# Will this change to a Trainium2 kernel pass its check?

The kernel runs 3 model parts in a row (gemma1b, dsv2, olmo1) on the 8 cores of one Trainium2 chip. It is written with Tile and Bass and kept as a source tree under src/, which a build step joins into one file. The check builds it, runs it in the instruction-level simulator with the race detector on, and compares the outputs with a reference. The source before the change passes.

## The change

~~~diff
--- a/src/common/exchange.py
+++ b/src/common/exchange.py
@@ -21,10 +21,10 @@
     phys = logical_to_physical_core_id(arm.logical - arm.logical % 8 + rank, arm.node_id_4)
     to = PhysicalAddress.from_phys(phys, node_id=arm.node_id_4)
     return to.pnc, to.rid, get_dma_mask_from_physical(int(arm) % 128, phys)
-def to_rank0(tc, every, mine):
+def to_rank0(tc, every, mine, stream):
     nc = tc.nc
     nc.sync.dma_start(every[0], mine)
-    with tc.collective(replica_groups=CHIP, shared_outs=[every[:]], sems=1, stream="rows") as cc:
+    with tc.collective(replica_groups=CHIP, shared_outs=[every[:]], sems=1, stream=stream) as cc:
         (arrived,) = cc.sems
         for arm in tc.SwitchCoreId(engines=[mybir.EngineType.Pool], n=128):
             rank = arm.logical % 8
--- a/src/common/stream.py
+++ b/src/common/stream.py
@@ -22,8 +22,8 @@
     def run(self, batches):
         for loads in batches:
             self.batch(*loads)
-def columns(tensor, source, count, dst=None):
+def pieces(tensor, source, cuts, dst=None):
     dst = tensor[:] if dst is None else dst
-    step = source.shape[2] // count
-    return [(tensor, source[:, :, at : at + step], dst[:, :, at : at + step]) for at in range(0, source.shape[2], step)]
+    edges = [0, *cuts, source.shape[1]]
+    return [(tensor, source[:, a:z, :], dst[:, a:z, :]) for a, z in zip(edges, edges[1:])]
 
--- a/src/dsv2/ffn.py
+++ b/src/dsv2/ffn.py
@@ -25,9 +25,9 @@
 def first(env, m):
     nc, b = env.nc, env.banks
     with env.lanes.section("dsv2.ffn", [m.hall2, m.gate, m.up, m.down, m.act, m.hida, m.hidb, m.parta, *b[:7]]) as s:
-        nc.gpsimd.memset(m.hida[:, 5, :], 0.0)
-        clear = s.pool.up(nc.gpsimd.memset(m.hidb[:, 5, :], 0.0))
-        nc.vector.wait_ge(s.pool.sem, clear)
+        nc.vector.memset(m.hida[:, 5, :], 0.0)
+        clear = s.dve.up(nc.vector.memset(m.hidb[:, 5, :], 0.0))
+        nc.vector.wait_ge(s.dve.sem, clear)
         ready = _lift(nc, s, m, b[0:3], TILES_ROWS, m.hida, 0, FIRST, env.stream.tick)
         nc.scalar.preload_act_table_set(LOG_EXP)
         _lower(nc, s, m, b[3:7], range(TILES), m.hida, m.parta, ready, 8 * FIRST)
--- a/src/dsv2/layer.py
+++ b/src/dsv2/layer.py
@@ -1,8 +1,8 @@
-from src.common.stream import columns
+from src.common.stream import pieces
 def rows(env, name):
     return env.ins["dsv2_" + name].rearrange("(k p) n -> p k n", p=128)
 def attention_loads(env, m):
-    return [[(w, rows(env, name))] for w, name in ((m.wkv, "w_kv"), (m.wq, "w_q"), (m.lift, "w_lift"), (m.wo, "w_o"))]
+    return {name: [(w, rows(env, name))] for w, name in ((m.wkv, "w_kv"), (m.wq, "w_q"), (m.lift, "w_lift"), (m.wo, "w_o"))}
 def pack(env, m):
     nc = env.nc
     with env.lanes.section("dsv2.pack", [m.wq, m.wkv, m.wqr, m.wkr]) as s:
@@ -12,10 +12,8 @@
         s.pool.up(nc.gpsimd.tensor_copy(m.wqr[:].rearrange("p k (h e) -> p k h e", h=2), q))
 def lift_loads(env, m):
     body = lambda t: t[:, : 16 * 684].rearrange("p (k n) -> p k n", k=16)
-    return [[(m.gate, rows(env, "w_gate"), body(m.gate))], columns(m.up, rows(env, "w_up"), 2, body(m.up))]
+    return [*pieces(m.gate, rows(env, "w_gate"), (4, 8, 12), body(m.gate)), (m.up, rows(env, "w_up"), body(m.up))]
 def lower_loads(env, m):
     down = env.ins["dsv2_w_down"]
-    body = down[:640, :].rearrange("(k p) n -> p k n", p=128)
-    parts = [*columns(m.down, body, 4, m.down[:, :5, :]), (m.down, down[640:, :], m.down[:44, 5, :])]
-    return [parts[:2], parts[2:]]
+    return [(m.down, down[:640, :].rearrange("(k p) n -> p k n", p=128), m.down[:, :5, :]), (m.down, down[640:, :], m.down[:44, 5, :])]
 
--- a/src/dsv2/output.py
+++ b/src/dsv2/output.py
@@ -7,6 +7,6 @@
     with lanes.section("dsv2.rows", [m.y1t, c.ident, m.nat, b[4], b[5]]) as s:
         leave.rows(nc, s, b[4:6], c.ident, lambda k: m.y1t[:, k, :], OWN, TILES, m.nat)
     every = nc.dram_tensor("y1_all", [8, OWN, WIDTH], BF16)
-    to_rank0(tc, every, m.nat[:OWN, :])
+    to_rank0(tc, every, m.nat[:OWN, :], "y1")
     return every, lambda: nc.sync.dma_start(out.rearrange("(j c) d -> c j d", c=8), every[:, :, :])
 
--- a/src/dsv2/plan.py
+++ b/src/dsv2/plan.py
@@ -37,7 +37,7 @@
     "hall2": (A + 3328, [128, 8, 16, 32], BF16),
     "act": (A + 34560, [128, 3, 208], F32),
     "hida": (A + 19744, [128, 6, 48], BF16),
-    "hidb": (A + 20736, [128, 6, 208], BF16),
+    "hidb": (A, [128, 6, 208], BF16),
     "parta": (A + 23232, [128, 8, 16, 6], BF16),
     "sumsa": (A + 24768, [128, 8, 16, 6], BF16),
     "partb": (A + 37920, [128, 8, 16, 26], BF16),
--- a/src/gemma1b/layer.py
+++ b/src/gemma1b/layer.py
@@ -1,12 +1,10 @@
-from src.common.stream import columns
 from src.gemma1b.config import HIDDEN_TILES
 def rows(env, name):
     return env.ins["gemma1b_" + name].rearrange("(k p) n -> p k n", p=128)
 def attention_loads(env, m):
     return [[(w, rows(env, name))] for w, name in ((m.wk, "w_k"), (m.wv, "w_v"), (m.wq, "w_q"), (m.wo, "w_o"))]
 def lift_loads(env, m):
-    up = columns(m.up, rows(env, "w_up"), 2)
-    return [[(m.gate, rows(env, "w_gate"))], [up[0]], [up[1]]]
+    return [[(m.gate, rows(env, "w_gate"))], [(m.up, rows(env, "w_up"))]]
 def lower_loads(env, m):
     down = env.ins["gemma1b_w_down"]
     full = len(HIDDEN_TILES) - 1
--- a/src/gemma1b/output.py
+++ b/src/gemma1b/output.py
@@ -2,11 +2,12 @@
 from src.common.arena import BF16
 from src.common.exchange import to_rank0
 from src.gemma1b.config import OWN, TILES, WIDTH
-def run(env, m, out):
-    tc, nc, lanes, c, b = env.tc, env.nc, env.lanes, env.c, env.banks
-    with lanes.section("gemma.rows", [c.y0t, c.ident, m.nat, b[4], b[5]]) as s:
-        leave.rows(nc, s, b[4:6], c.ident, lambda k: c.y0t[:, k, :], OWN, TILES, m.nat)
-    every = nc.dram_tensor("y0_all", [8, OWN, WIDTH], BF16)
-    to_rank0(tc, every, m.nat[:OWN, :])
-    return lambda: nc.sync.dma_start(out.rearrange("(j c) d -> c j d", c=8), every[:, :, :])
+def rows(env, m):
+    c, b = env.c, env.banks
+    with env.lanes.section("gemma.rows", [c.y0t, c.ident, m.nat, b[4], b[5]]) as s:
+        leave.rows(env.nc, s, b[4:6], c.ident, lambda k: c.y0t[:, k, :], OWN, TILES, m.nat)
+def send(env, m, out):
+    every = env.nc.dram_tensor("y0_all", [8, OWN, WIDTH], BF16)
+    to_rank0(env.tc, every, m.nat[:OWN, :], "y0")
+    return lambda: env.nc.sync.dma_start(out.rearrange("(j c) d -> c j d", c=8), every[:, :, :])
 
--- a/src/gemma1b/queries.py
+++ b/src/gemma1b/queries.py
@@ -9,6 +9,8 @@
         for part in range(2):
             for k in range(TILES):
                 last = nc.tensor.matmul(b[5 + part][:, :Q], m.wq[:, k, 128 * part : 128 * part + 128], m.hq[:, :, k, :], start=k == 0, stop=k == TILES - 1)
+                if part + k == 0:
+                    env.stream.tick()
             ready.append(s.pe.up(last))
         lo, hi = b[5][:, :Q], b[6][:, :Q]
         view = lambda ap: ap.rearrange("p (c t) -> p c t", c=8)
--- a/src/olmo1/layer.py
+++ b/src/olmo1/layer.py
@@ -1,11 +1,11 @@
 def loads(env, m):
     rows = lambda name: env.ins["olmo1_" + name].rearrange("(k p) n -> p k n", p=128)
     cache = lambda name: env.ins["olmo1_" + name].rearrange("b h s e -> s (b h) e")
-    wo = rows("w_o")
-    return [[load] for load in (
-        (m.k, cache("k_past")),
-        (m.wq, rows("w_q")), (m.wk, rows("w_k")), (m.wv, rows("w_v")),
-        (m.v, cache("v_past")),
-        (m.wo0, wo[:, 0:8, :]), (m.wo1, wo[:, 8:16, :]),
-    )]
+    k, wo = cache("k_past"), rows("w_o")
+    return {
+        "k0": [(m.k, k[:, :48, :], m.k[:, :48, :])], "k1": [(m.k, k[:, 48:, :], m.k[:, 48:, :])],
+        "qkv": [(m.wq, rows("w_q")), (m.wk, rows("w_k")), (m.wv, rows("w_v"))],
+        "v": [(m.v, cache("v_past"))],
+        "wo": [(m.wo0, wo[:, 0:8, :]), (m.wo1, wo[:, 8:16, :])],
+    }
 
--- a/src/schedule.py
+++ b/src/schedule.py
@@ -41,24 +41,26 @@
     o = env.arena.lay("olmo", o_plan.TABLE)
     t = setup.place(nc, env.arena)
     with tc.manual_schedule():
-        gemma_attention(env, g, t)
-        more = gemma_ffn(env, g, d)
-        dsv2_attention(env, d, g, more)
-        store0 = dsv2_out(env, d, g, o, outs)
+        gemma_attention(env, g, d, t)
+        gemma_ffn(env, g, d)
+        dsv2_attention(env, d, g)
+        dsv2_out(env, d, g, o)
         d_ffn.first(env, d)
         env.stream.gate()
-        env.stream.run(o_layer.loads(env, o)[2:])
-        y1, store1 = tail(env, d, o, outs)
+        more = o_layer.loads(env, o)
+        env.stream.batch(*more["k1"])
+        env.stream.batch(*more["qkv"])
+        store0, y1, store1 = tail(env, g, d, o, outs, more)
         o_output.clear(env, o)
         on_rank0(tc, lambda: (store0(), o_output.residual(env, o, y1), store1()))
         o_output.finish(env, o, outs[2])
-def gemma_attention(env, g, t):
-    nc, tc = env.nc, env.tc
+def gemma_attention(env, g, d, t):
+    nc, tc, stream = env.nc, env.tc, env.stream
     setup.load_first(nc, env.ins, env.c, t)
     pid = nc.sync.partition_id()
     g_entry.load(nc, env.ins, g, pid)
     setup.load_own(nc, env.ins, env.c, t, pid)
-    env.stream.run(g_layer.attention_loads(env, g))
+    stream.run(g_layer.attention_loads(env, g))
     nc.scalar.preload_act_table_set(LOG_EXP)
     with Round(tc, [g.hq[:], g.kvall[:], g.ysums[:], g.hall[:]]) as r:
         setup.fill_first(nc, env.lanes, env.arena, env.c, t)
@@ -69,27 +71,31 @@
         setup.load_rest(nc, env.ins, env.c, t)
         setup.mask(nc, env.lanes, env.c, t)
         g_queries.run(env, g)
-        env.stream.gate()
-        env.stream.run(g_layer.lift_loads(env, g))
+        stream.gate()
+        stream.run(g_layer.lift_loads(env, g))
         g_scores.run(env, g)
         g_mix.run(env, g)
         r.scatter(2, g.yhead[:])
         g_attn_out.run(env, g)
-        env.stream.gate()
-        env.stream.run(g_layer.lower_loads(env, g))
+        stream.gate()
+        more = d_layer.attention_loads(env, d)
+        stream.batch(*more["w_o"], *more["w_lift"])
         r.gather(3, g.h2[:])
         setup.fill_rest(nc, env.lanes, env.arena, env.c, t)
 def gemma_ffn(env, g, d):
+    stream = env.stream
     g_ffn.lift(env, g)
-    env.stream.gate()
-    env.stream.run(d_layer.attention_loads(env, d))
+    stream.gate()
+    stream.run(g_layer.lower_loads(env, g))
+    more = d_layer.attention_loads(env, d)
+    stream.batch(*more["w_kv"])
+    stream.batch(*more["w_q"])
     d_ffn.prepare(env, d)
-    first, *more = d_layer.lift_loads(env, d)
-    env.stream.batch(*first)
+    stream.batch(d_layer.lift_loads(env, d)[0])
     g_ffn.lower(env, g)
-    return more
-def dsv2_attention(env, d, g, more):
-    nc, tc = env.nc, env.tc
+def dsv2_attention(env, d, g):
+    nc, tc, stream = env.nc, env.tc, env.stream
+    more = d_layer.lift_loads(env, d)
     with Round(tc, [g.sumsa[:], d.hall[:], d.latall[:]]) as r:
         r.scatter(0, g.parta[:])
         d_layer.pack(env, d)
@@ -97,8 +103,8 @@
         g_ffn.lift_piece(env, g, 0, 4)
         nc.scalar.preload_act_table_set(LOG_EXP)
         g_fold.run(env, g, second=False)
-        env.stream.gate()
-        env.stream.run(more)
+        stream.gate()
+        stream.batch(*more[1:3])
         d_entry.run(env, d)
         r.gather(1, d.h[:])
         d_latent.run(env, d)
@@ -107,26 +113,25 @@
         g_ffn.lift_piece(env, g, 4, 7)
         nc.scalar.preload_act_table_set(LOG_EXP)
         d_queries.run(env, d)
-        env.stream.gate()
+        stream.gate()
+        stream.batch(*more[3:])
         d_ffn.prepare_lower(env, d)
-        env.stream.run(d_layer.lower_loads(env, d))
+        stream.batch(*d_layer.lower_loads(env, d))
         d_keys.run(env, d)
     d_scores.run(env, d)
     d_mix.run(env, d)
-def dsv2_out(env, d, g, o, outs):
+def dsv2_out(env, d, g, o):
     with Round(env.tc, [d.sums[:], d.hall2[:], g.sumsb[:]]) as r:
         r.scatter(0, d.part[:])
-        env.stream.run(o_layer.loads(env, o)[:1])
         g_ffn.lower_piece(env, g, 0, 9)
         r.scatter(2, g.partb[:])
         d_attn_out.run(env, d)
         env.stream.gate()
-        env.stream.run(o_layer.loads(env, o)[1:2])
+        env.stream.batch(*o_layer.loads(env, o)["k0"])
         r.gather(1, d.h[:])
         o_cache.run(env, o, 0, 48)
         g_fold.run(env, g, second=True)
-    return g_output.run(env, g, outs[0])
-def tail(env, d, o, outs):
+def tail(env, g, d, o, outs, more):
     nc, tc = env.nc, env.tc
     with Round(tc, [d.sumsa[:], o.hall[:], o.mixall[:], d.sumsb[:]]) as r:
         r.scatter(0, d.parta[:])
@@ -134,8 +139,12 @@
         d_ffn.lift_piece(env, d, 0, 2)
         nc.scalar.preload_act_table_set(LOG_EXP)
         d_fold.run(env, d, second=False)
+        env.stream.gate()
+        env.stream.batch(*more["v"])
+        env.stream.batch(*more["wo"])
         o_entry.run(env, o, d.y1t)
         r.gather(1, o.h[:])
+        g_output.rows(env, g)
         nc.scalar.preload_act_table_set(SILU)
         d_ffn.lift_piece(env, d, 2, 6)
         nc.scalar.preload_act_table_set(LOG_EXP)
@@ -148,5 +157,6 @@
         r.gather(2, o.mix[:])
         d_fold.run(env, d, second=True)
         o_output.project(env, o)
-    return d_output.run(env, d, outs[1])
+    store0 = g_output.send(env, g, outs[0])
+    return store0, *d_output.run(env, d, outs[1])
 
~~~

## Review

The diff moves dsv2's hidb from A + 20736 to A in src/dsv2/plan.py and changes its clear from Pool to DVE. Which tiles of dsv2 lie at A up to the end of hidb, and what is A in this table?

~~~text
$ cat -n src/dsv2/plan.py | sed -n '1,75p'
1	from src.common.arena import BF16, F32, WEIGHT as W, WORK as A
2	TABLE = {
3	    "wkv": (W + 69312, [128, 16, 576], BF16),
4	    "wq": (W + 87744, [128, 16, 384], BF16),
5	    "wqr": (W + 100032, [128, 16, 128], BF16),
6	    "lift": (W + 104128, [128, 4, 512], BF16),
7	    "wo": (W + 108224, [128, 2, 2048], BF16),
8	    "gate": (W + 116416, [128, 11040], BF16),
9	    "up": (W, [128, 11040], BF16),
10	    "down": (W + 22080, [128, 6, 2048], BF16),
11	    "wkr": (A + 25152, [128, 16, 128], BF16),
12	    "hall": (W + 138496, [128, 8, 16, 32], BF16),
13	    "xg": (A + 13280, [128, 16, 32], F32),
14	    "sq": (A + 15328, [128, 16, 32], BF16),
15	    "lv": (A + 13280, [128, 4, 256], BF16),
16	    "h": (A + 16352, [128, 16, 32], BF16),
17	    "rs": (A + 17376, [128, 32], F32),
18	    "lat": (A + 17504, [128, 5, 32], BF16),
19	    "latg": (A + 17824, [128, 4, 32], F32),
20	    "lsq": (A + 18336, [128, 4, 32], BF16),
21	    "lrs": (A + 18592, [128, 32], F32),
22	    "mix": (A + 18720, [128, 2, 256], BF16),
23	    "latall": (A + 29920, [128, 8, 5, 32], BF16),
24	    "q": (A + 32480, [128, 3, 256], BF16),
25	    "kn": (A + 34016, [128, 2, 256], BF16),
26	    "kr": (A + 35040, [128, 2, 256], BF16),
27	    "v": (A + 36064, [128, 2, 256], BF16),
28	    "t": (A + 47008, [128, 2, 256], F32),
29	    "sm": (W + 146688, [128, 4, 256], F32),
30	    "st": (A + 53888, [128, 16], F32),
31	    "p": (W + 138496, [128, 4, 256], F32),
32	    "pn": (W + 142592, [128, 4, 256], BF16),
33	    "pt": (W + 144640, [128, 2, 2, 256], BF16),
34	    "part": (A + 37088, [128, 8, 16, 32], BF16),
35	    "sums": (A + 22848, [128, 8, 16, 32], BF16),
36	    "x1": (A + 32480, [128, 16, 32], F32),
37	    "hall2": (A + 3328, [128, 8, 16, 32], BF16),
38	    "act": (A + 34560, [128, 3, 208], F32),
39	    "hida": (A + 19744, [128, 6, 48], BF16),
40	    "hidb": (A + 20736, [128, 6, 208], BF16),
41	    "parta": (A + 23232, [128, 8, 16, 6], BF16),
42	    "sumsa": (A + 24768, [128, 8, 16, 6], BF16),
43	    "partb": (A + 37920, [128, 8, 16, 26], BF16),
44	    "sumsb": (A + 44576, [128, 8, 16, 26], BF16),
45	    "y1t": (A + 51232, [128, 16, 32], BF16),
46	    "nat": (A + 26304, [128, 2048], BF16),
47	}
~~~

In that table hidb now spans A to A + 2496 (6 x 208 x 2 bytes), and no other dsv2 tile starts below A + 3328. The diff also keeps gemma's nat alive longer, since g_output.rows fills it and g_output.send reads it later. Which gemma tiles, nat included, lie at A to A + 2496, and where is nat?

~~~text
$ cat -n src/gemma1b/plan.py | sed -n '1,60p'
1	from src.common.arena import BF16, F32, WEIGHT as W, WORK as A
2	TABLE = {
3	    "wk": (W, [128, 9, 256], BF16),
4	    "wv": (W + 4608, [128, 9, 256], BF16),
5	    "wq": (W + 9216, [128, 9, 256], BF16),
6	    "wo": (W + 13824, [128, 2, 1152], BF16),
7	    "gate": (W + 22080, [128, 9, 864], BF16),
8	    "up": (W + 37632, [128, 9, 864], BF16),
9	    "down": (W + 53184, [128, 7, 1152], BF16),
10	    "xo": (A, [128, 1152], BF16),
11	    "xt": (A + 2304, [128, 9, 48], F32),
12	    "sq": (A + 4032, [128, 9, 48], BF16),
13	    "xg": (A + 4896, [128, 9, 48], F32),
14	    "rs": (A + 49600, [128, 48], F32),
15	    "kprod": (A + 6624, [128, 4, 48], F32),
16	    "ksq": (A + 7392, [128, 2, 48], BF16),
17	    "krs": (A + 7584, [128, 48], F32),
18	    "kvo": (A + 7776, [128, 4, 48], BF16),
19	    "kvall": (A + 8160, [128, 8, 4, 48], BF16),
20	    "hmine": (A + 11232, [128, 8, 9, 24], BF16),
21	    "hq": (A + 39712, [128, 8, 9, 24], BF16),
22	    "vt": (A + 47008, [128, 2, 384], BF16),
23	    "v": (A + 43168, [128, 3, 256], BF16),
24	    "qprod": (A + 15168, [128, 4, 192], F32),
25	    "qsq": (A + 18240, [128, 2, 192], BF16),
26	    "qrs": (A + 19008, [128, 192], F32),
27	    "qt": (A + 19776, [128, 2, 192], BF16),
28	    "sm": (A + 20544, [128, 2, 384], F32),
29	    "p": (A + 23616, [128, 2, 384], F32),
30	    "pn": (A + 26688, [128, 2, 384], BF16),
31	    "pt": (A + 28224, [128, 3, 192], BF16),
32	    "st": (A + 29376, [128, 16], F32),
33	    "mix": (A + 29440, [128, 2, 192], BF16),
34	    "yhead": (A + 15168, [128, 8, 9, 24], BF16),
35	    "ysums": (A + 49792, [128, 8, 9, 24], BF16),
36	    "t": (A + 30208, [128, 9, 48], F32),
37	    "h2": (A + 31936, [128, 9, 48], BF16),
38	    "x1": (A + 45280, [128, 9, 48], F32),
39	    "hall": (A + 32800, [128, 8, 9, 48], BF16),
40	    "act": (A, [128, 3, 256], F32),
41	    "hida": (A + 3072, [128, 7, 256], BF16),
42	    "hidb": (A + 52096, [128, 7, 128], BF16),
43	    "parta": (A + 6912, [128, 8, 9, 32], BF16),
44	    "partb": (A, [128, 8, 9, 16], BF16),
45	    "sumsa": (A + 20544, [128, 8, 9, 32], BF16),
46	    "sumsb": (A + 49792, [128, 8, 9, 16], BF16),
47	    "fold": (A + 11520, [128, 9, 32], F32),
48	    "fsq": (A + 12672, [128, 9, 32], BF16),
49	    "nat": (A + 47008, [128, 1152], BF16),
50	}
~~~

Gemma's nat is A + 47008 to A + 49312, inside dsv2's sumsb at A + 44576 to A + 51232. Gemma's partb at A to A + 2304 lies under the new hidb. Two hazards: sumsb against nat, and hidb against partb's scatter. Where does the tail scatter into sumsb relative to the new rows and send points, in the source before the change?

~~~text
$ cat -n src/schedule.py | sed -n '92,155p'
92	    nc, tc = env.nc, env.tc
93	    with Round(tc, [g.sumsa[:], d.hall[:], d.latall[:]]) as r:
94	        r.scatter(0, g.parta[:])
95	        d_layer.pack(env, d)
96	        nc.scalar.preload_act_table_set(GELU)
97	        g_ffn.lift_piece(env, g, 0, 4)
98	        nc.scalar.preload_act_table_set(LOG_EXP)
99	        g_fold.run(env, g, second=False)
100	        env.stream.gate()
101	        env.stream.run(more)
102	        d_entry.run(env, d)
103	        r.gather(1, d.h[:])
104	        d_latent.run(env, d)
105	        r.gather(2, d.lat[:])
106	        nc.scalar.preload_act_table_set(GELU)
107	        g_ffn.lift_piece(env, g, 4, 7)
108	        nc.scalar.preload_act_table_set(LOG_EXP)
109	        d_queries.run(env, d)
110	        env.stream.gate()
111	        d_ffn.prepare_lower(env, d)
112	        env.stream.run(d_layer.lower_loads(env, d))
113	        d_keys.run(env, d)
114	    d_scores.run(env, d)
115	    d_mix.run(env, d)
116	def dsv2_out(env, d, g, o, outs):
117	    with Round(env.tc, [d.sums[:], d.hall2[:], g.sumsb[:]]) as r:
118	        r.scatter(0, d.part[:])
119	        env.stream.run(o_layer.loads(env, o)[:1])
120	        g_ffn.lower_piece(env, g, 0, 9)
121	        r.scatter(2, g.partb[:])
122	        d_attn_out.run(env, d)
123	        env.stream.gate()
124	        env.stream.run(o_layer.loads(env, o)[1:2])
125	        r.gather(1, d.h[:])
126	        o_cache.run(env, o, 0, 48)
127	        g_fold.run(env, g, second=True)
128	    return g_output.run(env, g, outs[0])
129	def tail(env, d, o, outs):
130	    nc, tc = env.nc, env.tc
131	    with Round(tc, [d.sumsa[:], o.hall[:], o.mixall[:], d.sumsb[:]]) as r:
132	        r.scatter(0, d.parta[:])
133	        nc.scalar.preload_act_table_set(SILU)
134	        d_ffn.lift_piece(env, d, 0, 2)
135	        nc.scalar.preload_act_table_set(LOG_EXP)
136	        d_fold.run(env, d, second=False)
137	        o_entry.run(env, o, d.y1t)
138	        r.gather(1, o.h[:])
139	        nc.scalar.preload_act_table_set(SILU)
140	        d_ffn.lift_piece(env, d, 2, 6)
141	        nc.scalar.preload_act_table_set(LOG_EXP)
142	        o_token.run(env, o)
143	        o_cache.run(env, o, 48, 96)
144	        d_ffn.lower_piece(env, d, 0, 16)
145	        r.scatter(3, d.partb[:])
146	        o_scores.run(env, o)
147	        o_mix.run(env, o)
148	        r.gather(2, o.mix[:])
149	        d_fold.run(env, d, second=True)
150	        o_output.project(env, o)
151	    return d_output.run(env, d, outs[1])
~~~

Lines 129 to 151 put r.scatter(3, d.partb[:]) at 145, after the diff's g_output.rows (below 138) and before g_output.send (below 150), so in source order the scatter into sumsb stands between nat's writer and its reader. What does Round make other cores wait for before they write a receiver's sumsb? The diff's to_rank0 is in src/common/exchange.py.

~~~text
$ cat -n src/common/exchange.py | sed -n '1,80p'
1	from concourse import mybir
2	from concourse.libnrt import get_dma_mask_from_physical, logical_to_physical_core_id, PhysicalAddress
3	CHIP = [list(range(8))]
4	class Round:
5	    def __init__(self, tc, into):
6	        self.tc, self.into = tc, into
7	    def __enter__(self):
8	        self.ctx = self.tc.collective(replica_groups=CHIP, shared_outs=self.into, sems=len(self.into))
9	        self.cc = self.ctx.__enter__()
10	        return self
11	    def __exit__(self, *exc):
12	        return self.ctx.__exit__(*exc)
13	    def _send(self, i, mine, **how):
14	        count = self.cc.remote_dma_broadcast_einops(self.into[i], mine, remote_sem=self.cc.sems[i], **how)
15	        self.cc.wait_inc(self.cc.sems[i], count, acquire=[self.into[i]])
16	    def gather(self, i, mine, pattern="R p n t -> S p R n t"):
17	        self._send(i, mine, repeat=pattern)
18	    def scatter(self, i, mine, pattern="R p S n t -> S p R n t"):
19	        self._send(i, mine, rearrange=pattern)
20	def _route(arm, rank):
21	    phys = logical_to_physical_core_id(arm.logical - arm.logical % 8 + rank, arm.node_id_4)
22	    to = PhysicalAddress.from_phys(phys, node_id=arm.node_id_4)
23	    return to.pnc, to.rid, get_dma_mask_from_physical(int(arm) % 128, phys)
24	def to_rank0(tc, every, mine):
25	    nc = tc.nc
26	    nc.sync.dma_start(every[0], mine)
27	    with tc.collective(replica_groups=CHIP, shared_outs=[every[:]], sems=1, stream="rows") as cc:
28	        (arrived,) = cc.sems
29	        for arm in tc.SwitchCoreId(engines=[mybir.EngineType.Pool], n=128):
30	            rank = arm.logical % 8
31	            if rank:
32	                pid, rid, mask = _route(arm, 0)
33	                cc.remote_dma(every[rank], mine, remote_sem=arrived, pid=pid, routing_id=rid, dma_engine_mask=mask)
34	            else:
35	                cc.wait_entry_barrier(synchronizes=[every[:]])
36	                phys = [logical_to_physical_core_id(arm.logical + r, arm.node_id_4) for r in range(8)]
37	                total = sum(get_dma_mask_from_physical(p, phys[0]).bit_count() for p in phys[1:])
38	                cc.wait_inc(arrived, total, acquire=[every[:]])
39	def on_rank0(tc, body):
40	    for arm in tc.SwitchCoreId(engines=[mybir.EngineType.SP], n=128):
41	        if arm.logical % 8 == 0:
42	            body()
~~~

Lines 14 to 19 show _send giving cc.wait_inc the semaphore cc.sems[i] and the receiving buffer in acquire=; nothing there names nat, and lines 24 to 38 read mine by nc.sync and cc.remote_dma outside lanes. The plans take their base offsets from src/common/arena.py. What do src/common/arena.py's lines do with the offsets, and do they track overlaps?

~~~text
$ grep -rnE . src/common/arena.py
1:from types import SimpleNamespace
2:from concourse import mybir
3:BF16, F32 = mybir.dt.bfloat16, mybir.dt.float32
4:CONST, WORK, WEIGHT, END = 0, 7936, 62016, 212800
5:class Arena:
6:    def __init__(self, nc, stack):
7:        self.nc = nc
8:        self.base = -(-nc.sbuf_base // 64) * 64
9:        self.slab = stack.enter_context(nc.sbuf_tensor("arena", [128, END // 4], F32, align_bytes=64))
10:        assert nc.sbuf_base - self.base >= END, (nc.sbuf_base, self.base)
11:        self.banks = [stack.enter_context(nc.psum_tensor(f"bank{i}", [128, 512], F32)) for i in range(8)]
12:    def lay(self, prefix, table):
13:        out = {}
14:        for name, (at, shape, dtype) in table.items():
15:            size = 2 if dtype == BF16 else 4
16:            for n in shape[1:]:
17:                size *= n
18:            assert at % 32 == 0 and at + size <= END, (prefix, name, at, size)
19:            out[name] = self.nc.alloc_sbuf_tensor_at(f"{prefix}_{name}", shape, dtype, offset=self.base + at)
20:        return SimpleNamespace(**out)
21:def half(bank):
22:    return bank[:, :].bitcast(BF16)
~~~

Arena line 19 places each table entry at a raw offset, and line 18 asserts only alignment and end, so nat and sumsb are two names for shared bytes with no overlap check there. Where does lib define data races, stale owners and shared_outs?

~~~text
$ grep -rnE 'shared_outs|[Dd]ata.?[Rr]ace|race_detect|RaceCond|class .*Race|stale|uninit' lib/concourse
(library or docs, not printed)
~~~

Among the lib hits, race_detector.pyi defines RaceCondition and SemaphoreRace; the hits did not show how shared bytes or owners are judged. The diff's sections list m.nat and m.hidb, so what does lanes.section do at entry and exit with its listed tensors?

~~~text
$ grep -rnE . src/common/lanes.py
grep: src/common/lanes.py: No such file or directory
~~~

The lanes question stays open, because no src/common/lanes.py exists. The names in the diff and in lines 131 to 149 still give the accesses. Where is section defined, and which lines over the whole of src name nat, sumsb, partb or hidb?

~~~text
$ grep -rnE 'def section|\.nat\b|\.sumsb\b|\.partb\b|\.hidb\b' src
src/gemma1b/output.py:7:    with lanes.section("gemma.rows", [c.y0t, c.ident, m.nat, b[4], b[5]]) as s:
src/gemma1b/output.py:8:        leave.rows(nc, s, b[4:6], c.ident, lambda k: c.y0t[:, k, :], OWN, TILES, m.nat)
src/gemma1b/output.py:10:    to_rank0(tc, every, m.nat[:OWN, :])
src/gemma1b/fold.py:8:    sums = m.sumsb if second else m.sumsa
src/gemma1b/ffn.py:33:    with lanes.section("gemma.lift", [m.hall, m.gate, m.up, m.act, m.hidb, *b[: min(3, last - first)]]) as s:
src/gemma1b/ffn.py:34:        _lift(nc, s, m, b[0:3], TILES_ROWS[first:last], m.hidb, FIRST, OWN)
src/gemma1b/ffn.py:37:    with lanes.section("gemma.lower", [m.hidb, m.down, m.partb, *b[3 : 3 + min(3, last - first)]]) as s:
src/gemma1b/ffn.py:38:        _lower(nc, s, m, b[3:6], range(first, last), m.hidb, m.partb, (), 8 * (OWN - FIRST))
src/schedule.py:117:    with Round(env.tc, [d.sums[:], d.hall2[:], g.sumsb[:]]) as r:
src/schedule.py:121:        r.scatter(2, g.partb[:])
src/schedule.py:131:    with Round(tc, [d.sumsa[:], o.hall[:], o.mixall[:], d.sumsb[:]]) as r:
src/schedule.py:145:        r.scatter(3, d.partb[:])
src/common/order.py:34:    def section(self, name, uses):
src/dsv2/output.py:7:    with lanes.section("dsv2.rows", [m.y1t, c.ident, m.nat, b[4], b[5]]) as s:
src/dsv2/output.py:8:        leave.rows(nc, s, b[4:6], c.ident, lambda k: m.y1t[:, k, :], OWN, TILES, m.nat)
src/dsv2/output.py:10:    to_rank0(tc, every, m.nat[:OWN, :])
src/dsv2/fold.py:8:    sums = m.sumsb if second else m.sumsa
src/dsv2/ffn.py:27:    with env.lanes.section("dsv2.ffn", [m.hall2, m.gate, m.up, m.down, m.act, m.hida, m.hidb, m.parta, *b[:7]]) as s:
src/dsv2/ffn.py:29:        clear = s.pool.up(nc.gpsimd.memset(m.hidb[:, 5, :], 0.0))
src/dsv2/ffn.py:36:    with env.lanes.section("dsv2.lift", [m.hall2, m.gate, m.up, m.act, m.hidb, *b[5 : 5 + min(3, last - first)]]) as s:
src/dsv2/ffn.py:37:        _lift(nc, s, m, b[5:8], TILES_ROWS[first:last], m.hidb, FIRST, OWN)
src/dsv2/ffn.py:40:    with env.lanes.section("dsv2.lower", [m.hidb, m.down, m.partb, *b[5 : 5 + min(3, last - first)]]) as s:
src/dsv2/ffn.py:41:        _lower(nc, s, m, b[5:8], range(first, last), m.hidb, m.partb, (), 8 * (OWN - FIRST))
~~~

The grep placed section in src/common/order.py line 34 and showed scatter(3, d.partb[:]) at schedule line 145, with sumsb picked at dsv2/fold.py line 8. Does section order its users, and do cross-core arrivals take part in that?

~~~text
$ cat -n src/common/order.py | sed -n '1,80p'
1	ENGINES = ("pe", "act", "dve", "pool")
2	class Line:
3	    def __init__(self, sem):
4	        self.sem, self.n = sem, 0
5	    def up(self, ins):
6	        ins.then_inc(self.sem, 1)
7	        self.n += 1
8	        return self.n
9	class Section:
10	    def __init__(self, tc, name, sems, uses):
11	        self.tc, self.name, self.uses, self.done = tc, name, list(uses), {}
12	        self.lines = {e: Line(sems[e]) for e in ENGINES}
13	        self.early = set()
14	    def __enter__(self):
15	        self.pe, self.act, self.dve, self.pool = (self.lines[e] for e in ENGINES)
16	        self.ctx = self.tc.tile_critical(name=self.name, done=self.done)
17	        self.ctx.__enter__()
18	        return self
19	    def free(self, line, count, *tensors):
20	        self.done.setdefault((line.sem, count), []).extend(t[:] for t in tensors)
21	        self.early |= {id(t) for t in tensors}
22	    def __exit__(self, *exc):
23	        if exc[0] is None:
24	            last = [t[:] for t in self.uses if id(t) not in self.early]
25	            for line in self.lines.values():
26	                if line.n:
27	                    self.done.setdefault((line.sem, line.n), []).extend(last)
28	        return self.ctx.__exit__(*exc)
29	class Lanes:
30	    RING = 4
31	    def __init__(self, tc):
32	        self.tc, self.turn = tc, 0
33	        self.sets = [{e: tc.alloc_semaphore(f"lane_{e}{i}") for e in ENGINES} for i in range(self.RING)]
34	    def section(self, name, uses):
35	        sems = self.sets[self.turn % self.RING]
36	        self.turn += 1
37	        return Section(self.tc, name, sems, uses)
~~~

Lines 12 to 36 hand section's uses to tc.tile_critical and never mention other cores; how tile_critical compares bytes was not shown. What do the docs say of a collective's shared_outs?

~~~text
$ grep -rnE 'shared_outs|entry barrier|entry_barrier|acquire=' docs
(library or docs, not printed)
~~~

The hit at docs/trainium-docs/programming-models/02-tile.md line 87 speaks of other cores' writes and of shared_outs. That leaves open what happens to a local write between entry and arrival. Do the neighbouring lines say whether Tile orders, refuses or ignores nat's local write inside that window?

~~~text
$ cat -n docs/trainium-docs/programming-models/02-tile.md | sed -n '66,125p'
(library or docs, not printed)
~~~

Lines 66 to 125 did not say whether nat's later local write is refused. The Tile API stub named at line 110 of that page is tile_rust.pyi. Does it define the entry barrier's timing against later local users of a shared_outs tile?

~~~text
$ grep -rnE 'shared_outs|entry barrier|entry_barrier' lib/concourse/tile_rust.pyi
(nothing)
~~~

That search in tile_rust.pyi printed nothing, so the entry barrier's timing stays unread. The offsets stand: nat at A + 47008 to A + 49312 lies wholly inside sumsb at A + 44576 to A + 51232, and both are now live in the tail. hidb against partb, the regrouped loads and the stream names remain open. Does the check report a race on these bytes?

## Verdict

1. The change moves gemma's nat fill from the end of dsv2_out into the tail's Round, after r.gather(1, o.h[:]), and its send to after that Round.
2. gemma1b/plan.py:49 puts nat at A + 47008, 1152 x 2 = 2304 bytes. dsv2/plan.py:44 puts sumsb at A + 44576, 8 x 16 x 26 x 2 = 6656 bytes, ending at A + 51232. nat lies wholly inside; arena.py:18 checks alignment and end, not overlap.
3. Before, fill and send preceded the tail's Round (schedule.py:128), whose shared_outs list sumsb at 131.
4. Now nat is written after that Round's entry. r.scatter(3, d.partb[:]) at 145 lets peers write sumsb; exchange.py:15 ties the arrivals to the receiving buffer through acquire=. No line read makes a peer wait for this core's fill: gather 1 precedes it and gather 2 follows scatter 3. Fill and arrival are unordered writes.
5. Even in the favourable order, sumsb overwrites nat before the send, so y0 would likely be wrong; the race likely is reported first.
6. Open: hidb at A to A + 2496 covers gemma's partb (A to A + 2304), whose scatter at 121 must have finished reading; its release was not read. Also open: regrouped loads with the extra tick, and streams y0 and y1. These weigh less than the proved overlap.

Forecast: data race.

## The check

~~~text
tile_stack_gemma1b_dsv2_olmo1.py: 49 modules, 1504 lines
E   concourse.bass_interp.WorkerRaceCondition: Worker process crashed during simulation: 1 (exit code 1), 2 (exit code 1), 3 (exit code -15), 6 (exit code 1), 7 (exit code 1), 8 (exit code 1)
E   Worker 1 raised bass_rust.RaceCondition: Multi-core race on timed_kernel/dsv2_sumsb_200: prior op issued by core 0, current op issued by core 2 (detected on core 0)
E   WRITE(timed_kernel/dsv2_sumsb_200) without proper synchronization with prior op WRITE(timed_kernel/gemma_nat_158) which is core 0 Activation instruction #123, but this WRITE is only synchronized with core 0 Activation instructions through #122.
E   Prior Instruction I-2465 : ACT TensorCopy wait:S[lane_pe1]>=52 out=[dt.bfloat16@timed_kernel/gemma_nat_158_set:[[1152, 48], [1, 1024]]] in=[dt.bfloat16@bank4_set:[[1024, 48], [1, 1024]]]  update:S[lane_act1]++1 layer=timed_kernel
E   Current Instruction I-2956 :  PL RemoteDMABroadcastHostgenTriggerAnt wait:S[lane_pe0]>=42 out=[dt.bfloat16@timed_kernel/dsv2_sumsb_200_set:[[3328, 128], [1, 3328]]] in=[dt.bfloat16@timed_kernel/dsv2_partb_199_set:[[3328, 128], [1, 3328]]] contiguous_bytes=832 remote_sem=131 remote_sem_name=collective_5_88 local_sem_update=SyncUpdate(sync_type='semaphore', id=134, ant_name='DMAHOSTGEN0_88', update_mode='sem-add-imm', update_value=16, update_reg=None) src_stride_d=832 src_stride_i=262144 src_stride_j=0 dst_stride_s=832 dst_stride_i=262144 dst_stride_j=0 dim_i=128 dim_j=1 dst_shared=False cce=0 cce_dtype=0 replica_group_size=8 port_peer_only=False  layer=timed_kernel
E   Prior WRITE AP: PhysicalAccessPattern(ap=[[1152, 48], [1, 1024]], offset=0, dtype=dt.bfloat16, dynamic_ap_info=None, memref='timed_kernel/gemma_nat_158', memsetref='timed_kernel/gemma_nat_158_set', shape_register=None, bass_ap=None)
E   Current WRITE AP: PhysicalAccessPattern(ap=[[3328, 128], [1, 416]], offset=832, dtype=dt.bfloat16, dynamic_ap_info=None, memref='timed_kernel/dsv2_sumsb_200', memsetref='timed_kernel/dsv2_sumsb_200_set', shape_register=None, bass_ap=None)
E   Shadow view of prior WRITE:1666
E   Shadow view of current WRITE:2356
E   Prior Instruction Traceback:
E     File "test_sim_stack_gemma1b_dsv2_olmo1.py", line 1161, in test_tile_stack_gemma1b_dsv2_olmo1
E       _rtest()
E     File "test_sim_stack_gemma1b_dsv2_olmo1.py", line 867, in test_tile_stack_gemma1b_dsv2_olmo1
E       _ret = tile_stack_gemma1b_dsv2_olmo1_kernel(tc, ins, outs)
E     File "src/main.py:17, in tile_stack_gemma1b_dsv2_olmo1_kernel
E       schedule__run(tc, {name: ap for name, ap in ins.items()}, outs, stack)
E     File "src/schedule.py:53, in schedule__run
E       store0, y1, store1 = schedule__tail(env, g, d, o, outs, more)
E     File "src/schedule.py:147, in schedule__tail
E       gemma1b_output__rows(env, g)
E     File "src/gemma1b/output.py:8, in gemma1b_output__rows
E       common_leave__rows(env.nc, s, b[4:6], c.ident, lambda k: c.y0t[:, k, :], gemma1b_config__OWN, gemma1b_config__TILES, m.nat)
E     File "src/common/leave.py:17, in common_leave__rows
E       act.up(nc.scalar.copy(dst, got))
E   Current Instruction Traceback:
E     File "test_sim_stack_gemma1b_dsv2_olmo1.py", line 1161, in test_tile_stack_gemma1b_dsv2_olmo1
E       _rtest()
E     File "test_sim_stack_gemma1b_dsv2_olmo1.py", line 867, in test_tile_stack_gemma1b_dsv2_olmo1
E       _ret = tile_stack_gemma1b_dsv2_olmo1_kernel(tc, ins, outs)
E     File "src/main.py:17, in tile_stack_gemma1b_dsv2_olmo1_kernel
E       schedule__run(tc, {name: ap for name, ap in ins.items()}, outs, stack)
E     File "src/schedule.py:53, in schedule__run
E       store0, y1, store1 = schedule__tail(env, g, d, o, outs, more)
E     File "src/schedule.py:154, in schedule__tail
E       r.scatter(3, d.partb[:])
E     File "src/common/exchange.py:19, in scatter
E       self._send(i, mine, rearrange=pattern)
E     File "src/common/exchange.py:14, in _send
E       count = self.cc.remote_dma_broadcast_einops(self.into[i], mine, remote_sem=self.cc.sems[i], **how)
E     File "concourse/tile.py", line 989, in remote_dma_broadcast_einops
E     File "concourse/bass.py", line 830, in remote_dma_broadcast_einops
E   (The other workers' errors are in this exception's `raised`, and on stderr.)
1 failed
~~~

## Finding the cause

The check reports core 0's Activation write of gemma_nat (instruction #123) against core 2's scatter 3 into dsv2_sumsb at the same bytes. nat needs bytes untouched from that write to its send. Which bytes do the olmo1 tiles hold, and does any gap of 2304 bytes remain?

~~~text
$ cat -n src/olmo1/plan.py | sed -n '1,70p'
1	from src.common.arena import BF16, F32, WEIGHT as W, WORK as A
2	TABLE = {
3	    "k": (W + 71232, [128, 96, 128], BF16),
4	    "v": (W + 46656, [128, 96, 128], BF16),
5	    "wq": (W + 95808, [128, 16, 256], BF16),
6	    "wk": (W + 104000, [128, 16, 256], BF16),
7	    "wv": (W + 138496, [128, 16, 256], BF16),
8	    "wo0": (W + 112192, [128, 8, 256], BF16),
9	    "wo1": (W + 146688, [128, 8, 256], BF16),
10	    "mean": (A + 11520, [128, 6], F32),
11	    "cen": (A + 11552, [128, 16, 6], F32),
12	    "cg": (A + 11936, [128, 16, 6], F32),
13	    "sq": (A + 12320, [128, 16, 6], BF16),
14	    "rs": (A + 12512, [128, 8], F32),
15	    "h": (A + 12544, [128, 16, 6], BF16),
16	    "hall": (A + 13280, [128, 8, 16, 6], BF16),
17	    "qk": (A + 14816, [128, 192], BF16),
18	    "turned": (A + 15200, [128, 192], F32),
19	    "qr": (A + 15968, [128, 192], BF16),
20	    "vt": (A + 16352, [128, 96], F32),
21	    "prod": (A + 16736, [128, 96], F32),
22	    "s": (A + 17120, [128, 96], F32),
23	    "st": (A + 17504, [128, 16], F32),
24	    "p": (A + 17568, [128, 128], F32),
25	    "pn": (A + 18080, [128, 128], BF16),
26	    "pt": (A + 18336, [128, 96], BF16),
27	    "new": (A + 18528, [128, 128], F32),
28	    "t": (A + 19040, [128, 96], F32),
29	    "mix": (A + 19424, [128, 2, 48], BF16),
30	    "mixall": (A + 52256, [128, 8, 2, 48], BF16),
31	    "y": (A + 11520, [128, 256], BF16),
32	    "x": (A + 30400, [128, 2048], BF16),
33	    "yall": (A + 3328, [128, 8, 256], BF16),
34	    "out": (A + 7424, [128, 2048], BF16),
35	}
~~~

The olmo1 table leaves A + 20736 to A + 23232 free, since its tiles end at A + 19616 (mix) and resume at A + 30400 (x); that is hidb's old place. The crash list names workers 2, 3, 6, 7 and 8 besides worker 1. Do their messages in check.log name other tensors than nat and sumsb?

~~~text
$ grep -rnE 'RaceCondition: |without proper|raised|conflicting|uninit' check.log
31:bass_rust.RaceCondition: Multi-core race on timed_kernel/dsv2_sumsb_200: prior op issued by core 6, current op issued by core 2 (detected on core 6)
97:bass_rust.RaceCondition: Multi-core race on timed_kernel/dsv2_sumsb_200: prior op issued by core 1, current op issued by core 2 (detected on core 1)
163:bass_rust.RaceCondition: Multi-core race on timed_kernel/dsv2_sumsb_200: prior op issued by core 7, current op issued by core 2 (detected on core 7)
229:bass_rust.RaceCondition: Multi-core race on timed_kernel/dsv2_sumsb_200: prior op issued by core 0, current op issued by core 2 (detected on core 0)
295:bass_rust.RaceCondition: Multi-core race on timed_kernel/dsv2_sumsb_200: prior op issued by core 2, current op issued by core 5 (detected on core 2)
361:bass_rust.RaceCondition: Multi-core race on timed_kernel/dsv2_sumsb_200: prior op issued by core 5, current op issued by core 2 (detected on core 5)
425:E   concourse.bass_interp.WorkerRaceCondition: Worker process crashed during simulation: 1 (exit code 1), 2 (exit code 1), 3 (exit code -15), 6 (exit code 1), 7 (exit code 1), 8 (exit code 1)
426:E   Worker 1 raised bass_rust.RaceCondition: Multi-core race on timed_kernel/dsv2_sumsb_200: prior op issued by core 0, current op issued by core 2 (detected on core 0)
427:E   WRITE(timed_kernel/dsv2_sumsb_200) without proper synchronization with prior op WRITE(timed_kernel/gemma_nat_158) which is core 0 Activation instruction #123, but this WRITE is only synchronized with core 0 Activation instructions through #122.
474:E   (The other workers' errors are in this exception's `raised`, and on stderr.)
~~~

The olmo1 table left hidb's old bytes A + 20736 to A + 23232 free, with arena tiles other than the three plans not yet seen. Which lines outside the plans use the arena's offsets or WORK, such as setup's t?

~~~text
$ grep -rnE 'WORK|alloc_sbuf|\.lay\(|sbuf_tensor|CONST' src
src/olmo1/plan.py:1:from src.common.arena import BF16, F32, WEIGHT as W, WORK as A
src/gemma1b/plan.py:1:from src.common.arena import BF16, F32, WEIGHT as W, WORK as A
src/schedule.py:39:    g = env.arena.lay("gemma", g_plan.TABLE)
src/schedule.py:40:    d = env.arena.lay("dsv2", d_plan.TABLE)
src/schedule.py:41:    o = env.arena.lay("olmo", o_plan.TABLE)
src/common/arena.py:4:CONST, WORK, WEIGHT, END = 0, 7936, 62016, 212800
src/common/arena.py:9:        self.slab = stack.enter_context(nc.sbuf_tensor("arena", [128, END // 4], F32, align_bytes=64))
src/common/arena.py:19:            out[name] = self.nc.alloc_sbuf_tensor_at(f"{prefix}_{name}", shape, dtype, offset=self.base + at)
src/common/setup.py:21:    t = arena.lay("setup", TEMPS)
src/common/consts.py:3:from src.common.arena import BF16, CONST, F32
src/common/consts.py:15:    "ident": (CONST, [128, 128], BF16),
src/common/consts.py:16:    "ones": (CONST + 256, [128, 128], BF16),
src/common/consts.py:17:    "ident32": (CONST + 512, [128, 128], F32),
src/common/consts.py:18:    "turn32": (CONST + 1024, [128, 128], BF16),
src/common/consts.py:19:    "turn64": (CONST + 1280, [128, 128], BF16),
src/common/consts.py:20:    "gain": (CONST + 1536, [128, ROWS], F32),
src/common/consts.py:21:    "mask1": (CONST + 1920, [128, 2, 384], BF16),
src/common/consts.py:22:    "mask2": (CONST + 3456, [128, 2, 256], BF16),
src/common/consts.py:23:    "cos2": (CONST + 4480, [128, 256], BF16),
src/common/consts.py:24:    "sin2": (CONST + 4992, [128, 256], BF16),
src/common/consts.py:25:    "pos": (CONST + 5504, [128, 6], F32),
src/common/consts.py:26:    "eps": (CONST + 7424, [128, 4], F32),
src/common/consts.py:27:    "ones32": (CONST + 7456, [128, 1], F32),
src/common/consts.py:28:    "cos1": (CONST + 5536, [128, 48], BF16),
src/common/consts.py:29:    "sin1": (CONST + 5632, [128, 48], BF16),
src/common/consts.py:30:    "cosq": (CONST + 5728, [128, 192], BF16),
src/common/consts.py:31:    "sinq": (CONST + 6112, [128, 192], BF16),
src/common/consts.py:32:    "y0t": (CONST + 6528, [128, 9, 48], BF16),
src/common/env.py:11:        self.c = self.arena.lay("const", consts.TABLE)
src/dsv2/plan.py:1:from src.common.arena import BF16, F32, WEIGHT as W, WORK as A
~~~

All six errors in check.log name dsv2_sumsb, and the one printed with its prior write names gemma_nat. The offset grep showed lay calls for the three plans, setup's TEMPS and the constants below WORK; TEMPS was not read, and the diff shows setup's mask and fill_rest in gemma_attention. Does nat at A + 20352 cure the race and let the outputs match?

The message names core 0's Activation write of gemma_nat (gemma1b/output.py:8, leave.py:17) and core 2's broadcast into dsv2_sumsb (schedule.py:154). nat lies at A + 47008 to A + 49312 (1152 x 2 bytes), inside sumsb at A + 44576 to A + 51232. Moving g_output.rows into the tail, after r.gather(1, o.h[:]), put that write behind the last gather before r.scatter(3), and in the message core 2's send is ordered with Activation through #122, while the write is #123. A later send would also read overwritten bytes. The change moved hidb away from A + 20736, but left nat where it was. nat at A + 20352 to A + 22656 lies between dsv2's hida, ending at A + 20320, and sums, starting at A + 22848, and misses every olmo1 tile in the table.

~~~diff
--- a/src/gemma1b/plan.py
+++ b/src/gemma1b/plan.py
@@ -46,6 +46,6 @@
     "sumsb": (A + 49792, [128, 8, 9, 16], BF16),
     "fold": (A + 11520, [128, 9, 32], F32),
     "fsq": (A + 12672, [128, 9, 32], BF16),
-    "nat": (A + 47008, [128, 1152], BF16),
+    "nat": (A + 20352, [128, 1152], BF16),
 }
 
~~~

The check likely passes: the write of nat no longer shares bytes with sumsb, and its new bytes have no later tenant in the dsv2 or olmo1 tables up to the send. The two streams y0 and y1, which the stopped run had not finished, remain the least certain part.

~~~text
tile_stack_gemma1b_dsv2_olmo1.py: 49 modules, 1504 lines
Relative error of output 0 in the simulator: 5.047e-03
Relative error of output 1 in the simulator: 6.667e-03
Relative error of output 2 in the simulator: 7.557e-03
1 passed
~~~

## Why

The change moved g_output.rows, which fills gemma's nat, into the tail's Round in src/schedule.py, between r.gather(1, o.h[:]) and r.scatter(3, d.partb[:]). Nat, at A + 47008 to A + 49312, lies inside dsv2's sumsb, at A + 44576 to A + 51232, which peers write in that scatter. The check raised RaceCondition: core 2's send into sumsb was ordered with core 0's Activation instructions through #122, while the nat write was #123. Moving nat alone to A + 20352 made the check pass, which ties the failure to the shared bytes; no run varied the order alone.

In these runs, gemma's nat filled inside the Round on sumsb's bytes failed, whereas nat filled and sent ahead of that Round in source order, or filled inside it on bytes apart from sumsb, held.

Read before the verdict: src/dsv2/plan.py:1-75, src/gemma1b/plan.py:1-60, src/schedule.py:92-155, src/common/exchange.py:1-80, src/common/order.py:1-80, docs/trainium-docs/programming-models/02-tile.md:66-125.
